# Will this change to a Trainium2 kernel pass its check?

The kernel runs 3 model parts in a row (unet, mamba780, pythia1b) on the 8 cores of one Trainium2 chip. It is written with Tile and Bass and kept as a source tree under src/, which a build step joins into one file. The check builds it, runs it in the instruction-level simulator with the race detector on, and compares the outputs with a reference. The source before the change passes.

## The change

~~~diff
--- a/src/mamba/rows.py
+++ b/src/mamba/rows.py
@@ -1,7 +1,6 @@
 from src.common.exchange import to_rank0
-from src.common.kernel import ACT
+from src.common.kernel import ACT, ALU
 from src.mamba.config import CH, ROWS
-SLICES = tuple((i, n) for i in range(3) for n in range(3))
 def residual(k):
     s, p = k.sb, k.pool
     p.wait_ge(k.sem("un.y"), 4)
@@ -21,36 +20,40 @@
     for m in range(3):
         mm = pe.matmul(bank[:], s["gT"][:, m, 128 * i : 128 * i + 128], s["wor"][:, m, 512 * n : 512 * n + 512], start=(m == 0), stop=(m == 2))
     mm.then_inc(k.sem("mr.pe"), 1)
+def rounded(k, eng, j):
+    eng.wait_ge(k.sem("mr.ea"), 2 * j + 2)
+    eng.wait_ge(k.sem("mr.ed"), j + 1)
 def partial_send(k, j, banks):
-    s, a, p, ev, i = k.sb, k.act, k.pool, k.sem("mr.ev"), BLOCKS[j]
+    s, a, v, p, i = k.sb, k.act, k.dve, k.pool, BLOCKS[j]
     dst = s["pb"][:, j] if j < 2 else s["pb2"][:]
-    a.wait_ge(k.sem("mr.pool"), 1)
+    for eng in (a, v):
+        eng.wait_ge(k.sem("mr.pool"), 1)
     for n in range(3):
-        a.wait_ge(k.sem("mr.pe"), 3 * j + n + 1)
-        a.activation(dst[:, 512 * n : 512 * n + 512], banks[n][:], ACT.Identity, scale=s["rs"][:, i : i + 1]).then_inc(ev, 1)
-    if j == 0:
-        p.wait_ge(k.sem("mg.r24"), 64)
-    p.wait_ge(ev, 3 * j + 3)
+        eng, out = (v, dst[:, 1024:1536]) if n == 2 else (a, dst[:, 512 * n : 512 * n + 512])
+        eng.wait_ge(k.sem("mr.pe"), 3 * j + n + 1)
+        if n == 2:
+            v.tensor_scalar(out, banks[n][:], s["rs"][:, i : i + 1], None, ALU.mult).then_inc(k.sem("mr.ed"), 1)
+        else:
+            a.activation(out, banks[n][:], ACT.Identity, scale=s["rs"][:, i : i + 1]).then_inc(k.sem("mr.ea"), 1)
+    rounded(k, p, j)
     p.remote_dma_broadcast_einops(s["rb"][:, i], dst, remote_sem=k.sem("mr.r"), local_sem=k.sem("mr.l"), rearrange="R (S a) c -> S (R a) c")
 def finish(k, banks):
     s, pe, a = k.sb, k.pe, k.act
     pe.wait_ge(k.sem("mr.r"), 48)
     pe.wait_ge(k.sem("mr.dup"), 1)
-    for g in range(3):
-        group = [(32 * q, i, slice(512 * n, 512 * n + 512)) for q, (i, n) in enumerate(SLICES[4 * g : 4 * g + 4])]
-        for at, i, cols in group:
-            pe.matmul(banks[g][at : at + 32, :], s["pick"][:, 0:32], s["rb"][:, i, cols], start=True, stop=False, tile_position=(0, at))
-        for at, i, cols in group:
-            mm = pe.matmul(banks[g][at : at + 32, :], s["eye_bf"][0:ROWS, 0:32], s["rx"][:, i, cols], start=False, stop=True, tile_position=(0, at))
+    for i in range(3):
+        for lhs, src in ((s["pick"][:, 0:32], s["rb"]), (s["eye_bf"][0:ROWS, 0:32], s["rx"])):
+            for n in range(3):
+                mm = pe.matmul(banks[i][32 * n : 32 * n + 32, :], lhs, src[:, i, 512 * n : 512 * n + 512], start=(src is s["rb"]), stop=(src is s["rx"]),
+                               tile_position=(0, 32 * n))
         mm.then_inc(k.sem("mr.pe"), 1)
-    for g in range(3):
-        rows = 128 if g < 2 else 32
-        a.wait_ge(k.sem("mr.pe"), 10 + g)
-        a.copy(s["yb"][0:rows, g], banks[g][0:rows, :]).then_inc(k.sem("mr.y"), 1)
+    for i in range(3):
+        a.wait_ge(k.sem("mr.pe"), 10 + i)
+        a.copy(s["yb"][0:96, i], banks[i][0:96, :]).then_inc(k.sem("mr.y"), 1)
 def send(k, dram):
-    out = dram.rearrange("(i s a) c -> i s a c", i=3, s=8)
+    out = dram.rearrange("(i s a) c -> s a i c", i=3, s=8)
     def moves(r):
-        return [(out[i, r, :, 512 * n : 512 * n + 512], k.sb["yb"][32 * (x % 4) : 32 * (x % 4) + ROWS, x // 4]) for x, (i, n) in enumerate(SLICES)]
+        return [(out[r, :, :, 512 * n : 512 * n + 512], k.sb["yb"][32 * n : 32 * n + ROWS]) for n in range(3)]
     k.pool.wait_ge(k.sem("mr.y"), 3)
     k.sp.wait_ge(k.sem("mr.y"), 3)
     for dst, src in moves(0):
--- a/src/schedule.py
+++ b/src/schedule.py
@@ -129,55 +129,50 @@
     k.sp.wait_ge(k.sem("mg.r24"), 64)
     stream.issue(k, pythia.L_PO, pythia.last(k))
     m_output.sum24(k, b[6], b[7])
-    for x in (0, 1):
-        rows.partial_pe(k, x, b[3 + x])
     p_norm.mean(k, b[7])
-    rows.partial_pe(k, 2, b[5])
     p_norm.variance(k, b[7])
     load_table(k, EXP)
-    for x in (3, 4, 5):
-        rows.partial_pe(k, x, b[x - 3])
-    m_output.squares_scale(k)
-    rows.partial_send(k, 0, (b[3], b[4], b[5]))
-    rows.partial_send(k, 1, (b[0], b[1], b[2]))
     p_norm.affine(k, 0, "ha")
     p_norm.affine(k, 1, "hm")
     p_output.begin(k)
     p_qkv.project(k, 0, b[7])
-    k.pe.wait_ge(k.sem("mr.ev"), 6)
     p_qkv.project(k, 1, b[0])
     p_qkv.project(k, 2, b[1])
     p_qkv.finish(k, (b[7], b[0], b[1]), b[2])
     p_attention.scores(k, b[2], b[0])
     p_attention.softmax(k, b[0])
     ffn.up(k, b[6], range(0, 4))
-    k.pe.wait_ge(k.sem("mr.ev"), 3)
-    rows.partial_pe(k, 6, b[3])
     k.pe.wait_ge(k.sem("pq.dv"), 4)
     p_attention.turn(k, b[1], b[2])
     p_attention.mix(k, b[7])
-    rows.partial_pe(k, 7, b[4])
-    rows.partial_pe(k, 8, b[5])
-    rows.partial_send(k, 2, (b[3], b[4], b[5]))
     ffn.up(k, b[6], range(4, 8))
     load_table(k, GELU)
     ffn.gelu(k, b[6])
-    k.pe.wait_ge(k.sem("mr.ev"), 9)
     p_output.partial(k, b[0])
-    rows.finish(k, (b[3], b[4], b[5]))
+    m_output.squares_scale(k)
     p_output.send(k, b[0])
+    for x in range(6):
+        rows.partial_pe(k, x, b[1 + x])
+    rows.partial_send(k, 0, (b[1], b[2], b[3]))
+    rows.rounded(k, k.pe, 0)
+    for x in range(6, 9):
+        rows.partial_pe(k, x, b[x - 5])
+    rows.partial_send(k, 1, (b[4], b[5], b[6]))
+    rows.partial_send(k, 2, (b[1], b[2], b[3]))
+    p_output.reduce_dve(k)
+    p_output.rows(k, b[7])
+    rows.rounded(k, k.pe, 1)
+    rows.finish(k, (b[4], b[5], b[6]))
     rows.send(k, y1)
-    p_output.reduce_dve(k)
-    p_output.rows(k, b[2])
     k.sp.wait_ge(k.sem("un.own"), 16)
-    k.sp.wait_ge(k.sem("mo.own"), 16 * 9)
+    k.sp.wait_ge(k.sem("mo.own"), 16 * 3)
     on_rank0_wait(k, "un.rows", GAIN)
-    on_rank0_wait(k, "mo.rows", 9 * GAIN)
+    on_rank0_wait(k, "mo.rows", 3 * GAIN)
     k.pool.wait_ge(k.sem("po.y"), 16)
     k.pool.wait_ge(k.sem("agl"), PIECES * 5)
     k.pool.wait_ge(k.sem("mg.l"), 16 * 8)
     k.pool.wait_ge(k.sem("mr.l"), 16 * 3)
-    sends_done(k, 10)
+    sends_done(k, 4)
 def run(k):
     arena.place(k, unet.PLAN)
     arena.place(k, mamba.PLAN)
~~~

## Review

Nothing is printed yet beyond the change itself. The change moves the row partials behind p_output.partial, splits the drains over two engines and reshapes the final gather. What do the lines of src/mamba/rows.py before the change order and guard?

~~~text
$ cat -n src/mamba/rows.py | sed -n '1,80p'
1	from src.common.exchange import to_rank0
2	from src.common.kernel import ACT
3	from src.mamba.config import CH, ROWS
4	SLICES = tuple((i, n) for i in range(3) for n in range(3))
5	def residual(k):
6	    s, p = k.sb, k.pool
7	    p.wait_ge(k.sem("un.y"), 4)
8	    p.remote_dma_broadcast_einops(s["rx"][:, :, 0:1280], s["xt"][:, 0:3], remote_sem=k.sem("mr.x"), local_sem=k.sem("mg.l"), rearrange="R (S a) i c -> S a i (R c)")
9	def repeat(k):
10	    k.pool.wait_ge(k.sem("mr.x"), 16)
11	    k.pool.tensor_copy(k.sb["rx"][:, :, 1280:CH], k.sb["rx"][:, :, 0:256]).then_inc(k.sem("mr.dup"), 1)
12	def squares_send(k):
13	    s = k.sb
14	    k.pool.wait_ge(k.sem("mg.sq"), 3)
15	    k.pool.remote_dma_broadcast_einops(s["ssg"][:], s["ssq"][:], remote_sem=k.sem("mr.s"), local_sem=k.sem("mg.l"), repeat="R p i -> S p R i")
16	BLOCKS = (2, 1, 0)
17	def partial_pe(k, x, bank):
18	    s, pe, i, n = k.sb, k.pe, BLOCKS[x // 3], x % 3
19	    if x == 0:
20	        pe.wait_ge(k.sem("mg.t"), 4)
21	    for m in range(3):
22	        mm = pe.matmul(bank[:], s["gT"][:, m, 128 * i : 128 * i + 128], s["wor"][:, m, 512 * n : 512 * n + 512], start=(m == 0), stop=(m == 2))
23	    mm.then_inc(k.sem("mr.pe"), 1)
24	def partial_send(k, j, banks):
25	    s, a, p, ev, i = k.sb, k.act, k.pool, k.sem("mr.ev"), BLOCKS[j]
26	    dst = s["pb"][:, j] if j < 2 else s["pb2"][:]
27	    a.wait_ge(k.sem("mr.pool"), 1)
28	    for n in range(3):
29	        a.wait_ge(k.sem("mr.pe"), 3 * j + n + 1)
30	        a.activation(dst[:, 512 * n : 512 * n + 512], banks[n][:], ACT.Identity, scale=s["rs"][:, i : i + 1]).then_inc(ev, 1)
31	    if j == 0:
32	        p.wait_ge(k.sem("mg.r24"), 64)
33	    p.wait_ge(ev, 3 * j + 3)
34	    p.remote_dma_broadcast_einops(s["rb"][:, i], dst, remote_sem=k.sem("mr.r"), local_sem=k.sem("mr.l"), rearrange="R (S a) c -> S (R a) c")
35	def finish(k, banks):
36	    s, pe, a = k.sb, k.pe, k.act
37	    pe.wait_ge(k.sem("mr.r"), 48)
38	    pe.wait_ge(k.sem("mr.dup"), 1)
39	    for g in range(3):
40	        group = [(32 * q, i, slice(512 * n, 512 * n + 512)) for q, (i, n) in enumerate(SLICES[4 * g : 4 * g + 4])]
41	        for at, i, cols in group:
42	            pe.matmul(banks[g][at : at + 32, :], s["pick"][:, 0:32], s["rb"][:, i, cols], start=True, stop=False, tile_position=(0, at))
43	        for at, i, cols in group:
44	            mm = pe.matmul(banks[g][at : at + 32, :], s["eye_bf"][0:ROWS, 0:32], s["rx"][:, i, cols], start=False, stop=True, tile_position=(0, at))
45	        mm.then_inc(k.sem("mr.pe"), 1)
46	    for g in range(3):
47	        rows = 128 if g < 2 else 32
48	        a.wait_ge(k.sem("mr.pe"), 10 + g)
49	        a.copy(s["yb"][0:rows, g], banks[g][0:rows, :]).then_inc(k.sem("mr.y"), 1)
50	def send(k, dram):
51	    out = dram.rearrange("(i s a) c -> i s a c", i=3, s=8)
52	    def moves(r):
53	        return [(out[i, r, :, 512 * n : 512 * n + 512], k.sb["yb"][32 * (x % 4) : 32 * (x % 4) + ROWS, x // 4]) for x, (i, n) in enumerate(SLICES)]
54	    k.pool.wait_ge(k.sem("mr.y"), 3)
55	    k.sp.wait_ge(k.sem("mr.y"), 3)
56	    for dst, src in moves(0):
57	        k.sp.dma_start(out=dst, in_=src).then_inc(k.sem("mo.own"), 16)
58	    to_rank0(k, moves, "mo.rows")
~~~

Nothing is printed yet of the schedule apart from the change. The order of the calls on each engine decides most of the waits. What does src/schedule.py issue in lines 90 to 169 around the moved calls?

~~~text
$ cat -n src/schedule.py | sed -n '90,169p'
90	        m_conv.taps(k, x)
91	    load_table(k, SILU)
92	    for x in range(5):
93	        m_conv.activate(k, x)
94	    ssd.link(k, b[7])
95	    proj.gate(k, b[6], 1, "mg.z", 1)
96	    gate.copy_z(k, 1, b[6])
97	    ssd.turn(k)
98	    ssd.values(k)
99	    k.pe.wait_ge(k.sem("mf.ac"), 16)
100	    proj.gate(k, b[6], 0, "mg.z", 2)
101	    gate.copy_z(k, 0, b[6])
102	    gate.silu(k, 2)
103	    k.pe.wait_ge(k.sem("mf.ac"), 18)
104	    ssd.states(k, b[7], b[0])
105	    for c in (1, 0):
106	        gate.silu(k, c)
107	    ssd.inside(k, 2, b[4])
108	    ssd.carried(k, 2, b[7])
109	    gate.gate(k, 2, b[4])
110	    ssd.inside(k, 1, b[5])
111	    ssd.carried_pe(k, 1, b[0])
112	    ssd.inside(k, 0, b[3])
113	    gate.turn(k, 2, b[6])
114	    ssd.carried_dve(k, 1, b[0])
115	    m_output.partial24(k, b[7])
116	    k.pe.wait_ge(k.sem("mg.t"), 2)
117	    k.pe.wait_ge(k.sem("ms.dv"), 13)
118	    m_output.residual(k, b[4], b[6], b[0])
119	    for c, bank, out in ((1, b[5], b[1]), (0, b[3], b[2])):
120	        gate.gate(k, c, bank)
121	        gate.turn(k, c, out)
122	    rows.squares_send(k)
123	    p_prep.gains(k)
124	    warm(k, 5, k.ps[7])
125	def pythia_layer(k, y1):
126	    b = k.ps
127	    load_table(k, SQRT)
128	    k.sp.wait_ge(k.sem("mo.xp"), 1)
129	    k.sp.wait_ge(k.sem("mg.r24"), 64)
130	    stream.issue(k, pythia.L_PO, pythia.last(k))
131	    m_output.sum24(k, b[6], b[7])
132	    for x in (0, 1):
133	        rows.partial_pe(k, x, b[3 + x])
134	    p_norm.mean(k, b[7])
135	    rows.partial_pe(k, 2, b[5])
136	    p_norm.variance(k, b[7])
137	    load_table(k, EXP)
138	    for x in (3, 4, 5):
139	        rows.partial_pe(k, x, b[x - 3])
140	    m_output.squares_scale(k)
141	    rows.partial_send(k, 0, (b[3], b[4], b[5]))
142	    rows.partial_send(k, 1, (b[0], b[1], b[2]))
143	    p_norm.affine(k, 0, "ha")
144	    p_norm.affine(k, 1, "hm")
145	    p_output.begin(k)
146	    p_qkv.project(k, 0, b[7])
147	    k.pe.wait_ge(k.sem("mr.ev"), 6)
148	    p_qkv.project(k, 1, b[0])
149	    p_qkv.project(k, 2, b[1])
150	    p_qkv.finish(k, (b[7], b[0], b[1]), b[2])
151	    p_attention.scores(k, b[2], b[0])
152	    p_attention.softmax(k, b[0])
153	    ffn.up(k, b[6], range(0, 4))
154	    k.pe.wait_ge(k.sem("mr.ev"), 3)
155	    rows.partial_pe(k, 6, b[3])
156	    k.pe.wait_ge(k.sem("pq.dv"), 4)
157	    p_attention.turn(k, b[1], b[2])
158	    p_attention.mix(k, b[7])
159	    rows.partial_pe(k, 7, b[4])
160	    rows.partial_pe(k, 8, b[5])
161	    rows.partial_send(k, 2, (b[3], b[4], b[5]))
162	    ffn.up(k, b[6], range(4, 8))
163	    load_table(k, GELU)
164	    ffn.gelu(k, b[6])
165	    k.pe.wait_ge(k.sem("mr.ev"), 9)
166	    p_output.partial(k, b[0])
167	    rows.finish(k, (b[3], b[4], b[5]))
168	    p_output.send(k, b[0])
169	    rows.send(k, y1)
~~~

The printed lines show partial_pe at x equal to 0 waiting for mg.t at 4 on the tensor engine before any norm or projection matmul, and line 147 holding b[0] and b[1]. Hazards to open: banks b[0] to b[7] losing waits; gT, wor, rs, pb, pb2, rb, rx and yb outliving their place; shared counts mr.ev, mr.ea, mr.ed, mr.pe; queue order of the sends. The printed lines named the row tiles but not where they lie. The places and lifetimes decide whether the later reads meet another tensor's bytes. Where are gT, wor, rs, pb, pb2, rb, rx, yb, pick and ssg placed or used?

~~~text
$ grep -rnE '"(gT|wor|rs|pb|pb2|rb|rx|yb|pick|ssg|ssq|eye_bf)"' src
src/mamba/output.py:7:    wide, fold, eye, x = bank_a[:].bitcast(BF), bank_b[:].bitcast(BF), s["eye_bf"], s["xrow"]
src/mamba/output.py:39:            mm = pe.matmul(bank[32 * n : 32 * n + 32, :], s["gT24"][:, m], s["wor"][:, m, 512 * n : 512 * n + 512], start=(m == 0), stop=(m == 2),
src/mamba/output.py:46:    p.remote_dma_broadcast_einops(s["ssg24"][:].unsqueeze(2), s["ssq"][128 - LAST : 128, 2:3], repeat="R p i -> S p R i", **how)
src/mamba/output.py:53:    scale(k, k.sb["rs"][:], k.sb["ssg"][:].rearrange("p r i -> p i r"), k.sem("mr.dv"), 2, k.sem("mr.pool"))
src/mamba/output.py:59:            mm = pe.matmul(bank[:, LAST * ch : LAST * ch + LAST], s["r24"][:, h, 128 * ch : 128 * ch + 128], s["pick"][0:96, 32 + 24 * h : 56 + 24 * h],
src/mamba/decay.py:49:    pe.matmul(bank[:, 0 : 128 * n], s["eye_bf"][:], s["mask4"][:, 0 : 128 * n], start=True, stop=False)
src/mamba/rows.py:8:    p.remote_dma_broadcast_einops(s["rx"][:, :, 0:1280], s["xt"][:, 0:3], remote_sem=k.sem("mr.x"), local_sem=k.sem("mg.l"), rearrange="R (S a) i c -> S a i (R c)")
src/mamba/rows.py:11:    k.pool.tensor_copy(k.sb["rx"][:, :, 1280:CH], k.sb["rx"][:, :, 0:256]).then_inc(k.sem("mr.dup"), 1)
src/mamba/rows.py:15:    k.pool.remote_dma_broadcast_einops(s["ssg"][:], s["ssq"][:], remote_sem=k.sem("mr.s"), local_sem=k.sem("mg.l"), repeat="R p i -> S p R i")
src/mamba/rows.py:22:        mm = pe.matmul(bank[:], s["gT"][:, m, 128 * i : 128 * i + 128], s["wor"][:, m, 512 * n : 512 * n + 512], start=(m == 0), stop=(m == 2))
src/mamba/rows.py:26:    dst = s["pb"][:, j] if j < 2 else s["pb2"][:]
src/mamba/rows.py:30:        a.activation(dst[:, 512 * n : 512 * n + 512], banks[n][:], ACT.Identity, scale=s["rs"][:, i : i + 1]).then_inc(ev, 1)
src/mamba/rows.py:34:    p.remote_dma_broadcast_einops(s["rb"][:, i], dst, remote_sem=k.sem("mr.r"), local_sem=k.sem("mr.l"), rearrange="R (S a) c -> S (R a) c")
src/mamba/rows.py:42:            pe.matmul(banks[g][at : at + 32, :], s["pick"][:, 0:32], s["rb"][:, i, cols], start=True, stop=False, tile_position=(0, at))
src/mamba/rows.py:44:            mm = pe.matmul(banks[g][at : at + 32, :], s["eye_bf"][0:ROWS, 0:32], s["rx"][:, i, cols], start=False, stop=True, tile_position=(0, at))
src/mamba/rows.py:49:        a.copy(s["yb"][0:rows, g], banks[g][0:rows, :]).then_inc(k.sem("mr.y"), 1)
src/mamba/rows.py:53:        return [(out[i, r, :, 512 * n : 512 * n + 512], k.sb["yb"][32 * (x % 4) : 32 * (x % 4) + ROWS, x // 4]) for x, (i, n) in enumerate(SLICES)]
src/mamba/gate.py:24:    a.activation(s["sqj"][:], s["mg"][:, c], ACT.Square, accum_out=s["ssq"][:, c : c + 1]).then_inc(k.sem("mg.sq"), 1)
src/mamba/gate.py:30:        mm = pe.transpose(b[:, 128 * m : 128 * m + 128], s["mg"][:, c, 128 * m : 128 * m + 128], s["eye_bf"][:])
src/mamba/gate.py:37:    v.tensor_tensor(s["gT"][:, :, 128 * c : 128 * c + 128], src, gain.to_broadcast([128, 3, 128]), ALU.mult).then_inc(k.sem("mg.t"), 1)
src/mamba/plan.py:10:PLAN += pack("MO", 0, [("wor", (P, 3, CH), BF)])
src/mamba/plan.py:11:PLAN += pack("UG", 0, [("rx", (ROWS, 3, CH), BF), ("r24", (96, 2, CH), BF), ("link", (P, 384), BF), ("put2", (P, 2, 128), BF), ("pb", (P, 2, CH), BF),
src/mamba/plan.py:12:                       ("ssg24", (LAST, 8), F32), ("ssg", (P, 8, 3), F32)])
src/mamba/plan.py:13:PLAN += pack("UG", 9216, [("yb", (P, 3, 512), BF)])
src/mamba/plan.py:15:PLAN += pack("MA", 7680, [("rb", (P, 3, CH), BF)])
src/mamba/plan.py:19:PLAN += pack("UA", 19456, [("wcol", (P, 10), BF), ("pick", (P, 80), BF)])
src/mamba/plan.py:22:PLAN += pack("MA", 0, [("sz", (P, 3, MINE), BF), ("mg", (P, 3, MINE), BF), ("gT", (P, 3, 384), BF), ("sqj", (P, MINE), BF)])
src/mamba/plan.py:28:    ("tot", (P, 18), F32), ("er", (P, 18), F32), ("de", (P, 18), F32), ("et", (P, 18), F32), ("ssq", (P, 3), F32),
src/mamba/plan.py:29:    ("rs", (P, 3), F32), ("rs24", (24, 1), F32), ("pickx", (P, 80), F32)])
src/mamba/plan.py:30:PLAN += pack("UG", 12288, [("pb2", (P, CH), BF)])
src/mamba/plan.py:49:    return [[(k.sb["wor"][:, m], by[:, m]) for m in range(3)]]
src/mamba/ssd.py:23:    b4, b5, eye = k.ps[4][:].bitcast(BF), k.ps[5][:].bitcast(BF), s["eye_bf"]
src/mamba/prep.py:27:    eye, b = s["eye_bf"], bank[:].bitcast(BF)
src/mamba/prep.py:48:    v.tensor_copy(s["pick"][:], s["pickx"][:]).then_inc(dv, 1)
src/mamba/prep.py:53:        v.tensor_scalar(s["dg"][:, i], s["eye_bf"][:], s["tapc"][:, i : i + 1], None, ALU.mult)
src/mamba/prep.py:55:        mm = v.tensor_scalar(s["dskip"][:, m], s["eye_bf"][:], s["skc"][:, m : m + 1], None, ALU.mult)
src/pythia/attention.py:37:    pe.transpose(bank_p[:].bitcast(BF)[:, 0:TOK], s["pe1"][:, 0:PAST], s["eye_bf"][0:TOK, 0:TOK]).then_inc(ap, 1)
src/pythia/prep.py:19:    pe.transpose(b[:, 0:NROWS], s["prow"][:], s["eye_bf"][0:NROWS, 0:NROWS]).then_inc(k.sem("pp.pe"), 1)
src/pythia/prep.py:37:            mm = pe.transpose(bank[:, 128 * i : 128 * i + 128], s["kp"][:, b0 + i, 128 * m : 128 * m + 128], s["eye_bf"][:])
src/common/warm.py:3:        k.pe.matmul(bank[:], k.sb["eye_bf"][:], k.sb["warm"][:])
(47 lines in all)
~~~

The listings named the places: yb at UG 9216, pb2 at UG 12288, rb at MA 7680, gT in MA 0 and wor in MO 0. The neighbours outside the lines the grep printed are still unread. Who else lies on those bytes in src/mamba/plan.py?

~~~text
$ cat -n src/mamba/plan.py | sed -n '1,61p'
1	from concourse import bass
2	from src.common.arena import pack
3	from src.common.kernel import BF, F32, P
4	from src.mamba.config import BC, CH, CHUNKS, DT, EXTRA, LAST, MINE, ROWS, U, WIDTH, Z
5	from src.unet.plan import LOADS as UNET_LOADS
6	KC = CHUNKS + EXTRA
7	PLAN = pack("CONST", 4096, [("tri", (P, 128), F32), ("ones_f", (P, 128), F32), ("mask4", (P, 512), BF), ("mask_f", (P, 512), F32)])
8	PLAN += pack("MW", 0, [("win", (P, KC, WIDTH), BF)])
9	PLAN += pack("CONST", 1632, [("tri_bf", (P, 128), BF), ("dah", (P, 18), BF), ("dal", (P, 18), BF), ("gT24", (P, 3, 32), BF)])
10	PLAN += pack("MO", 0, [("wor", (P, 3, CH), BF)])
11	PLAN += pack("UG", 0, [("rx", (ROWS, 3, CH), BF), ("r24", (96, 2, CH), BF), ("link", (P, 384), BF), ("put2", (P, 2, 128), BF), ("pb", (P, 2, CH), BF),
12	                       ("ssg24", (LAST, 8), F32), ("ssg", (P, 8, 3), F32)])
13	PLAN += pack("UG", 9216, [("yb", (P, 3, 512), BF)])
14	PLAN += pack("UG", 15360, [("p24", (96, 512), BF)])
15	PLAN += pack("MA", 7680, [("rb", (P, 3, CH), BF)])
16	PLAN += pack("UA", 6400, [
17	    ("E", (P, 18, 128), BF), ("vald", (P, 3, MINE), BF), ("vald2", (P, 2, MINE), BF), ("S1", (P, MINE), BF), ("S2", (P, MINE), BF),
18	    ("ysum", (P, 2, MINE), F32)])
19	PLAN += pack("UA", 19456, [("wcol", (P, 10), BF), ("pick", (P, 80), BF)])
20	PLAN += pack("UA", 2560, [("xrow", (LAST, CH), BF), ("xres", (P, 12, LAST), BF)])
21	PLAN += pack("MA", 0, [("sq", (P, CHUNKS, 384), BF)])
22	PLAN += pack("MA", 0, [("sz", (P, 3, MINE), BF), ("mg", (P, 3, MINE), BF), ("gT", (P, 3, 384), BF), ("sqj", (P, MINE), BF)])
23	PLAN += pack("MA", 7680, [("Rb", (P, 384), F32), ("uS", (P, 5, 392), BF), ("valT", (P, 3, 384), BF), ("putT", (P, 384), BF), ("getT", (P, 384), BF)])
24	PLAN += pack("MA", 16992, [
25	    ("dg", (P, 20, 128), BF), ("dskip", (P, 3, 128), BF), ("mvrow", (17, 128), BF), ("trow", (4, 640), BF), ("brow3", (1, 18), BF),
26	    ("gcol", (P, 17), F32), ("tapc", (P, 20), F32), ("b18", (P, 18), F32), ("skc", (P, 3), F32), ("rst", (P, 3), F32),
27	    ("dx", (P, 18), F32), ("dl", (P, 18), F32), ("dt", (P, 18), F32), ("da", (P, 18), F32), ("na", (P, 6), F32), ("nrl", (P, 18), F32),
28	    ("tot", (P, 18), F32), ("er", (P, 18), F32), ("de", (P, 18), F32), ("et", (P, 18), F32), ("ssq", (P, 3), F32),
29	    ("rs", (P, 3), F32), ("rs24", (24, 1), F32), ("pickx", (P, 80), F32)])
30	PLAN += pack("UG", 12288, [("pb2", (P, CH), BF)])
31	FIRST = UNET_LOADS
32	L_Z, L_ZX, L_U, L_UX, L_BC, L_BCX, L_DT, L_DTX, L_O = range(FIRST, FIRST + 9)
33	LOADS = FIRST + 9
34	def _rows(dst, src):
35	    by = src.rearrange("(r q) n -> r q n", q=160)
36	    return [(dst[:, 0:8], src.rearrange("(r q) n -> q r n", q=160)[0:128])] + [(dst[:, 8 + h], by[:, 128 + h : 160 : 2]) for h in range(2)]
37	def _extra(dst, src):
38	    last = src[1408:1440].rearrange("(c h) n -> c h n", h=2)
39	    return [(dst[:, 10], src[1280:1408]), (dst[0:96, 11], src[1440:1536]), (dst[0:16, 12:14], last)]
40	def loads(k):
41	    win, w = k.sb["win"], {x: k.ins[f"mamba780_w_{x}"] for x in ("z", "u", "dt")}
42	    mine = w["u"][:, bass.ds(k.rank(k.sp) * MINE, MINE)]
43	    out = []
44	    for at, n, src in ((Z, MINE, w["z"]), (U, MINE, mine), (BC, 256, w["u"][:, 3072:3328]), (DT, 6, w["dt"])):
45	        out += [_rows(win[:, :, at : at + n], src[0:1280]), _extra(win[:, :, at : at + n], src)]
46	    return out
47	def output_loads(k):
48	    by = k.ins["mamba780_w_o"].rearrange("(m p) n -> p m n", p=128)
49	    return [[(k.sb["wor"][:, m], by[:, m]) for m in range(3)]]
50	def vectors(k):
51	    s, ins = k.sb, {x: k.ins[f"mamba780_{x}"] for x in ("g_a", "taps", "dt_bias", "a_log", "skip", "g_o")}
52	    g, r = ins["g_a"], s["mvrow"]
53	    by = g[0:1280].rearrange("(r q) -> r q", q=160)
54	    out = [(r[0:8, :], by[:, 0:128], False)]
55	    out += [(r[8 + h : 9 + h, :].rearrange("o (r c) -> o r c", r=8), by[:, 128 + h : 160 : 2].unsqueeze(0), True) for h in range(2)]
56	    out += [(r[10:11, :], g[1280:1408].unsqueeze(0), False), (r[11:12, 0:96], g[1440:1536].unsqueeze(0), False)]
57	    out += [(r[12 + h : 13 + h, 0:16], g[1408 + h : 1440 : 2].unsqueeze(0), True) for h in range(2)]
58	    out += [(r[14:17, :], ins["g_o"].rearrange("(m p) -> m p", p=128), False)]
59	    mine = ins["taps"][:, bass.ds(k.rank(k.act) * MINE, MINE)]
60	    out += [(s["trow"][:, 0:384], mine, False), (s["trow"][:, 384:640], ins["taps"][:, 3072:3328], False)]
61	    return out + [(s["brow3"][:, 6 * i : 6 * i + 6], ins[x].unsqueeze(0), False) for i, x in enumerate(("dt_bias", "a_log", "skip"))]
~~~

The listings gave the places of the row tiles in the plan of mamba and nothing of the pythia tiles. A later reader could meet other bytes if a pythia tile is written over gT, wor, rs, rb, rx or pb. What does src/pythia/plan.py place?

~~~text
$ cat -n src/pythia/plan.py | sed -n '1,38p'
1	from src.common.arena import pack
2	from src.common.kernel import BF, F32, P
3	from src.mamba.plan import LOADS as MAMBA_LOADS
4	from src.pythia.config import CHUNKS, HEAD, NROWS, OWN, TOK, UP
5	PLAN = pack("PK", 0, [("kT", (P, 2, TOK, 128), BF), ("pwq", (P, CHUNKS, HEAD), BF), ("pwk", (P, CHUNKS, HEAD), BF), ("pwv", (P, CHUNKS, HEAD), BF),
6	                      ("vp", (P, TOK, HEAD), BF)])
7	PLAN += pack("MA", 0, [("kp", (P, TOK, HEAD), BF)])
8	PLAN += pack("UW", 0, [("wup", (P, CHUNKS, 128 * UP), BF)])
9	PLAN += [("wdown", (P, UP, 2048), BF, "MW", 0), ("pwo", (P, 2, 2048), BF, "MW", 32768)]
10	PLAN += pack("SPARE", 3712, [("prow", (NROWS, 128), BF), ("pcol", (P, NROWS), F32), ("rot", (64, 64), BF)])
11	PLAN += pack("UA", 1280, [("y2row", (TOK, 2048), BF)])
12	PLAN += pack("UA", 6400, [
13	    ("xT", (P, CHUNKS, TOK), BF), ("ha", (P, CHUNKS, TOK), BF), ("hm", (P, CHUNKS, TOK), BF), ("pgain", (P, 4, CHUNKS, TOK), BF), ("pt1", (P, CHUNKS, TOK), BF),
14	    ("xf", (P, OWN, TOK), F32), ("xsq", (P, OWN, TOK), BF), ("xh", (P, OWN, TOK), BF), ("rsb", (P, TOK), F32), ("lnm", (P, TOK), F32), ("lnr", (P, TOK), F32),
15	    ("dgs", (TOK, TOK), F32), ("qk", (P, 2, 2, TOK), BF), ("vT", (P, 2, TOK), F32), ("prod", (P, 2, TOK), F32), ("sS", (P, TOK), F32),
16	    ("pe1", (TOK, 130), BF), ("pT", (P, TOK), BF), ("dg2", (TOK, 2, TOK), F32), ("rp", (P, 2, TOK), F32), ("mixT", (P, 2, TOK), BF),
17	    ("upb", (P, UP, TOK), F32), ("hid", (P, UP, TOK), BF), ("eye8", (P, 128), BF)])
18	PLAN += pack("MA", 0, [("rv", (P, 8, 2 * TOK), F32), ("po", (P, CHUNKS, TOK), F32), ("ysl", (P, 2, TOK), F32),
19	                          ("y2s", (TOK, HEAD), BF), ("smx", (TOK, 4), F32)])
20	L_KP, L_K, L_Q, L_V, L_VP, L_UP0, L_UP1, L_PO, L_DN0, L_DN1 = range(MAMBA_LOADS, MAMBA_LOADS + 10)
21	def _thirds(dst, src, cuts):
22	    return [(dst[:, a:b], src[:, a:b]) for a, b in zip(cuts, cuts[1:])]
23	def _rows(x):
24	    return x.rearrange("(k p) n -> p k n", p=128)
25	def early(k):
26	    past = k.ins["pythia1b_k_past"].rearrange("b o s e -> s (b o) e")
27	    return [_thirds(k.sb["kp"], past, (0, 8, 16, 24))]
28	def resident(k, names):
29	    past = k.ins["pythia1b_v_past"].rearrange("b o s e -> s (b o) e")
30	    return [_thirds(k.sb["vp"], past, (0, 8, 16, 24)) if x == "p" else _thirds(k.sb[f"pw{x}"], _rows(k.ins[f"pythia1b_w_{x}"]), (0, 6, 11, 16)) for x in names]
31	def up(k, half):
32	    cuts = (0, 3, 6, 8) if half == 0 else (8, 11, 14, 16)
33	    return [_thirds(k.sb["wup"], _rows(k.ins["pythia1b_w_up"]), cuts)]
34	def last(k):
35	    o, dn = _rows(k.ins["pythia1b_w_o"]), _rows(k.ins["pythia1b_w_down"])
36	    w = k.sb["pwo"]
37	    out = [[(w[:, 0], o[:, 0]), (w[:, 1, 0:1024], o[:, 1, 0:1024]), (w[:, 1, 1024:2048], o[:, 1, 1024:2048])]]
38	    return out + [_thirds(k.sb["wdown"], dn, cuts) for cuts in ((0, 2, 3, 4), (4, 6, 7, 8))]
~~~

The plans put rv, po, ysl, y2s and smx in MA from byte 0 and gT behind sz and mg, and rb at MA 7680. The orders of p_output.send, reduce_dve and rows now surround the moved partials. Which engines, banks and semaphores do begin, partial, send, reduce_dve and rows use?

~~~text
$ cat -n src/pythia/output.py | sed -n '1,50p'
1	from src.common.kernel import ALU, AXIS
2	from src.common.stream import RING, TURN, ring
3	from src.pythia.config import B_DOWN, B_O, CHUNKS, HEAD, TOK, UP
4	from src.pythia.plan import L_DN0, L_DN1, L_PO
5	def begin(k):
6	    k.dve.tensor_scalar(k.sb["eye8"][:], k.sb["eye"][:], 0.125, None, ALU.mult).then_inc(k.sem("po.dv"), 1)
7	    b = k.sb["pcol"]
8	    k.dve.tensor_tensor(b[:, B_O : B_O + 2], b[:, B_O : B_O + 2], b[:, B_DOWN : B_DOWN + 2], ALU.add).then_inc(k.sem("po.dv"), 1)
9	def partial(k, bank):
10	    s, pe = k.sb, k.pe
11	    pe.wait_ge(k.sem("po.dv"), 1)
12	    pe.wait_ge(k.sem("pn.ac"), 1)
13	    pe.matmul(bank[:, 0 : TOK * CHUNKS], s["eye8"][:], s["xT"][:].rearrange("p c t -> p (c t)"), start=True, stop=False, skip_group_check=True)
14	    pe.wait_ge(ring(k, L_PO), TURN * (L_PO // RING + 1))
15	    pe.wait_ge(k.sem("pa.dv"), 11)
16	    for o in range(CHUNKS):
17	        for m in range(2):
18	            pe.matmul(bank[:, TOK * o : TOK * o + TOK], s["pwo"][:, m, 128 * o : 128 * o + 128], s["mixT"][:, m], start=False, stop=False, skip_group_check=True)
19	    for load in (L_DN0, L_DN1):
20	        pe.wait_ge(ring(k, load), TURN * (load // RING + 1))
21	    pe.wait_ge(k.sem("pf.ac"), 1)
22	    for o in range(CHUNKS):
23	        for j in range(UP):
24	            mm = pe.matmul(bank[:, TOK * o : TOK * o + TOK], s["wdown"][:, j, 128 * o : 128 * o + 128], s["hid"][:, j], start=False,
25	                           stop=(j == UP - 1), skip_group_check=True)
26	    mm.then_inc(k.sem("po.pe"), 1)
27	def send(k, bank):
28	    s, v, p, dv = k.sb, k.dve, k.pool, k.sem("po.dv")
29	    v.wait_ge(k.sem("po.pe"), 1)
30	    v.tensor_copy(s["po"][:].rearrange("p c t -> p (c t)"), bank[:, 0 : TOK * CHUNKS]).then_inc(dv, 1)
31	    p.wait_ge(dv, 3)
32	    p.remote_dma_broadcast_einops(s["rv"][:], s["po"][:].rearrange("p c t -> p (c t)"), remote_sem=k.sem("po.r"), local_sem=k.sem("mg.l"),
33	                                  rearrange="R p (S f) -> S p R f")
34	def reduce_dve(k):
35	    s, v, dv = k.sb, k.dve, k.sem("po.dv")
36	    v.wait_ge(k.sem("po.r"), 16)
37	    v.tensor_reduce(s["ysl"][:].rearrange("p m t -> p (m t)"), s["rv"][:].rearrange("p r f -> p f r"), AXIS.X, ALU.add).then_inc(dv, 1)
38	    v.wait_ge(dv, 4)
39	    bias = s["pcol"][:, B_O : B_O + 2].unsqueeze(2).to_broadcast([128, 2, TOK])
40	    v.tensor_tensor(s["ysl"][:], s["ysl"][:], bias, ALU.add).then_inc(dv, 1)
41	def rows(k, bank):
42	    s, pe, v, p, dv = k.sb, k.pe, k.dve, k.pool, k.sem("po.dv")
43	    pe.wait_ge(dv, 5)
44	    for m in range(2):
45	        mm = pe.transpose(bank[0:TOK, 128 * m : 128 * m + 128], s["ysl"][:, m], s["eye"][:])
46	    mm.then_inc(k.sem("po.pe"), 1)
47	    v.wait_ge(k.sem("po.pe"), 2)
48	    v.tensor_copy(s["y2s"][:], bank[0:TOK, 0:HEAD]).then_inc(dv, 1)
49	    p.wait_ge(dv, 6)
50	    p.remote_dma_broadcast_einops(s["y2row"][:], s["y2s"][:], remote_sem=k.sem("po.y"), local_sem=k.sem("mg.l"), repeat="R p c -> S p (R c)")
~~~

The listing put squares_scale and the 24-row partial in mamba/output.py. squares_scale moves behind p_output.partial and may share counts. Which waits, scratch and engines do lines 28 to 79 use?

~~~text
$ cat -n src/mamba/output.py | sed -n '1,79p'
1	from src.common.kernel import ACT, ALU, AXIS, BF
2	from src.common.stream import RING, TURN, ring
3	from src.mamba.config import EPS, INNER, LAST
4	from src.mamba.plan import L_O
5	def residual(k, bank_a, bank_b, bank_c):
6	    s, pe, a = k.sb, k.pe, k.act
7	    wide, fold, eye, x = bank_a[:].bitcast(BF), bank_b[:].bitcast(BF), s["eye_bf"], s["xrow"]
8	    for ch in range(10):
9	        dst = wide[0:LAST, 128 * ch : 128 * ch + 128] if ch < 8 else fold[0:LAST, 128 * (ch - 8) : 128 * (ch - 7)]
10	        mm = pe.transpose(dst, s["yT"][:, ch, 384 - LAST : 384], eye[:])
11	    mm.then_inc(k.sem("mo.xp"), 1)
12	    by = x[:, 0:1280].rearrange("p (r q) -> p r q", q=160)
13	    a.wait_ge(k.sem("mo.xp"), 1)
14	    a.copy(by[:, :, 0:128], wide[0:LAST, 0:1024].rearrange("p (r q) -> p r q", q=128))
15	    for h in range(2):
16	        a.copy(by[:, :, 128 + h : 160 : 2], fold[0:LAST, 128 * h : 128 * h + 128].rearrange("p (r c) -> p r c", r=8)).then_inc(k.sem("mo.x"), 1)
17	    a.wait_ge(k.sem("mo.x"), 2)
18	    a.copy(x[:, 1280:1536], x[:, 0:256]).then_inc(k.sem("mo.x"), 1)
19	    turned = bank_c[:].bitcast(BF)[:, 0 : 12 * LAST]
20	    pe.wait_ge(k.sem("mo.x"), 3)
21	    for ch in range(12):
22	        mm = pe.transpose(turned[:, LAST * ch : LAST * ch + LAST], x[:, 128 * ch : 128 * ch + 128], eye[0:LAST, 0:LAST])
23	    mm.then_inc(k.sem("mo.xp"), 1)
24	    a.wait_ge(k.sem("mo.xp"), 2)
25	    a.copy(s["xres"][:].rearrange("p c t -> p (c t)"), turned).then_inc(k.sem("mo.x"), 1)
26	def scale(k, out, sums, dv, value, pool):
27	    v = k.dve
28	    v.tensor_reduce(out, sums, AXIS.X, ALU.add).then_inc(dv, 1)
29	    v.wait_ge(dv, value - 1)
30	    v.tensor_scalar(out, out, 1.0 / INNER, EPS, ALU.mult, ALU.add).then_inc(dv, 1)
31	    k.pool.wait_ge(dv, value)
32	    k.pool.tensor_tensor(out, out, k.sb["neghalf"][0 : out.shape[0], 0 : out.shape[1]], ALU.pow).then_inc(pool, 1)
33	def partial24(k, bank):
34	    s, pe, a, p = k.sb, k.pe, k.act, k.pool
35	    pe.wait_ge(ring(k, L_O), TURN * (L_O // RING + 1))
36	    pe.wait_ge(k.sem("mg.t"), 1)
37	    for m in range(3):
38	        for n in range(3):
39	            mm = pe.matmul(bank[32 * n : 32 * n + 32, :], s["gT24"][:, m], s["wor"][:, m, 512 * n : 512 * n + 512], start=(m == 0), stop=(m == 2),
40	                           tile_position=(0, 32 * n))
41	    mm.then_inc(k.sem("mo.pe24"), 1)
42	    a.wait_ge(k.sem("mo.pe24"), 1)
43	    a.copy(s["p24"][:], bank[0:96, :]).then_inc(k.sem("mo.p24"), 1)
44	    how = dict(remote_sem=k.sem("mg.r24"), local_sem=k.sem("mg.l"))
45	    p.wait_ge(k.sem("mg.sq"), 1)
46	    p.remote_dma_broadcast_einops(s["ssg24"][:].unsqueeze(2), s["ssq"][128 - LAST : 128, 2:3], repeat="R p i -> S p R i", **how)
47	    p.wait_ge(k.sem("mo.p24"), 1)
48	    for n in range(3):
49	        dst = s["r24"][:, :, 512 * n : 512 * n + 512]
50	        p.remote_dma_broadcast_einops(dst, s["p24"][32 * n : 32 * n + LAST, :], repeat="R (h a) c -> S (R a) h c", sizes={"h": 2}, **how)
51	def squares_scale(k):
52	    k.dve.wait_ge(k.sem("mr.s"), 16)
53	    scale(k, k.sb["rs"][:], k.sb["ssg"][:].rearrange("p r i -> p i r"), k.sem("mr.dv"), 2, k.sem("mr.pool"))
54	def sum24(k, bank, bank_s):
55	    s, pe, v, dv = k.sb, k.pe, k.dve, k.sem("mo.dv24")
56	    pe.wait_ge(k.sem("mg.r24"), 64)
57	    for ch in range(12):
58	        for h in range(2):
59	            mm = pe.matmul(bank[:, LAST * ch : LAST * ch + LAST], s["r24"][:, h, 128 * ch : 128 * ch + 128], s["pick"][0:96, 32 + 24 * h : 56 + 24 * h],
60	                           start=(h == 0), stop=(h == 1))
61	    mm.then_inc(k.sem("mo.pe24"), 1)
62	    v.wait_ge(k.sem("mg.r24"), 64)
63	    v.tensor_reduce(s["rs24"][:], s["ssg24"][:], AXIS.X, ALU.add).then_inc(dv, 1)
64	    v.wait_ge(dv, 1)
65	    v.tensor_scalar(s["dgs"][:], s["eye"][0:LAST, 0:LAST], s["rs24"][:], None, ALU.mult).then_inc(dv, 1)
66	    pe.wait_ge(dv, 2)
67	    pe.matmul(bank_s[:, 0:LAST], s["ones_f"][0:LAST, :], s["dgs"][:]).then_inc(k.sem("mo.pe24"), 1)
68	    v.wait_ge(k.sem("mo.pe24"), 3)
69	    v.tensor_scalar(s["rsb"][:], bank_s[:, 0:LAST], 1.0 / INNER, EPS, ALU.mult, ALU.add).then_inc(dv, 1)
70	    k.act.wait_ge(dv, 3)
71	    k.act.activation(s["rsb"][:], s["rsb"][:], ACT.Sqrt).then_inc(k.sem("mo.rs"), 1)
72	    v.wait_ge(k.sem("mo.rs"), 1)
73	    v.reciprocal(s["rsb"][:], s["rsb"][:]).then_inc(dv, 1)
74	    v.wait_ge(dv, 4)
75	    y = bank[:, 0 : 12 * LAST].rearrange("p (c t) -> p c t", t=LAST)
76	    v.tensor_tensor(s["xf"][:], y, s["rsb"][:].unsqueeze(1).to_broadcast([128, 12, LAST]), ALU.mult).then_inc(dv, 1)
77	    v.wait_ge(dv, 5)
78	    v.wait_ge(k.sem("mo.x"), 4)
79	    v.tensor_tensor(s["xT"][:, 0:12], s["xf"][:], s["xres"][:], ALU.add).then_inc(dv, 1)
~~~

The norm steps lose the mg.t wait that stood ahead of them. Which engines and waits does src/pythia/norm.py use?

~~~text
$ cat -n src/pythia/norm.py | sed -n '1,43p'
1	from src.common.kernel import ACT, ALU
2	from src.pythia.config import CH, CHUNKS, EPS, OWN, TOK
3	def total(k, src, out):
4	    order = [*range(OWN), *range(CHUNKS - OWN)]
5	    for i, ch in enumerate(order):
6	        mm = k.pe.matmul(out, k.sb["ones_bf"][:], src[:, ch], start=(i == 0), stop=(i == len(order) - 1))
7	    mm.then_inc(k.sem("pn.pe"), 1)
8	def mean(k, bank):
9	    s, v, pe, dv = k.sb, k.dve, k.pe, k.sem("pn.dv")
10	    x, xf = s["xT"][:, 0:OWN], s["xf"]
11	    pe.wait_ge(k.sem("mo.dv24"), 6)
12	    total(k, x, bank[:, 0:TOK])
13	    k.act.wait_ge(k.sem("mo.dv24"), 6)
14	    k.act.copy(s["xT"][:, OWN:CHUNKS], s["xT"][:, 0 : CHUNKS - OWN]).then_inc(k.sem("pn.ac"), 1)
15	    v.wait_ge(k.sem("pn.pe"), 1)
16	    v.tensor_scalar(s["lnm"][:], bank[:, 0:TOK], 1.0 / CH, None, ALU.mult).then_inc(dv, 1)
17	    v.wait_ge(dv, 1)
18	    v.tensor_tensor(xf[:], x, s["lnm"][:].unsqueeze(1).to_broadcast([128, OWN, TOK]), ALU.subtract).then_inc(dv, 1)
19	    v.wait_ge(dv, 2)
20	    v.tensor_tensor(s["xsq"][:], xf[:], xf[:], ALU.mult).then_inc(dv, 1)
21	def variance(k, bank):
22	    s, v, dv = k.sb, k.dve, k.sem("pn.dv")
23	    k.pe.wait_ge(dv, 3)
24	    total(k, s["xsq"], bank[:, TOK : 2 * TOK])
25	    v.wait_ge(k.sem("pn.pe"), 2)
26	    v.tensor_scalar(s["lnr"][:], bank[:, TOK : 2 * TOK], 1.0 / CH, EPS, ALU.mult, ALU.add).then_inc(dv, 1)
27	    k.act.wait_ge(dv, 4)
28	    k.act.activation(s["lnr"][:], s["lnr"][:], ACT.Sqrt).then_inc(k.sem("pn.ac"), 1)
29	    v.wait_ge(k.sem("pn.ac"), 2)
30	    v.reciprocal(s["lnr"][:], s["lnr"][:]).then_inc(dv, 1)
31	    v.wait_ge(dv, 5)
32	    v.tensor_tensor(s["xh"][:], s["xf"][:], s["lnr"][:].unsqueeze(1).to_broadcast([128, OWN, TOK]), ALU.mult).then_inc(dv, 1)
33	def affine(k, i, out):
34	    s, v, done = k.sb, k.dve, k.sem(("pn.h", "pn.m")[i])
35	    x, t, h = s["xh"], s["pt1"], s[out]
36	    v.wait_ge(k.sem("pg.dv"), 4)
37	    v.wait_ge(k.sem("pn.dv"), 6)
38	    if i:
39	        v.wait_ge(k.sem("pn.h"), 4)
40	    for n, (a, b) in enumerate(((0, OWN), (OWN, CHUNKS))):
41	        v.tensor_tensor(t[:, a:b], x[:, 0 : b - a], s["pgain"][:, 2 * i, a:b], ALU.mult).then_inc(done, 1)
42	        v.wait_ge(done, 2 * n + 1)
43	        v.tensor_tensor(h[:, a:b], t[:, a:b], s["pgain"][:, 2 * i + 1, a:b], ALU.add).then_inc(done, 1)
~~~

The printed schedule showed line 147 holding b[0] and b[1] for the old row banks. The changed order lets the projections write them directly. Which waits does src/pythia/qkv.py hold before and after its matmuls?

~~~text
$ cat -n src/pythia/qkv.py | sed -n '1,28p'
1	from src.common.kernel import ALU
2	from src.common.stream import RING, TURN, ring
3	from src.pythia.config import B_K, B_Q, B_V, CHUNKS, ROT, TOK
4	from src.pythia.plan import L_K, L_Q, L_V
5	WEIGHTS = (("pwq", L_Q), ("pwk", L_K), ("pwv", L_V))
6	def project(k, i, bank):
7	    s, pe = k.sb, k.pe
8	    w, load = WEIGHTS[i]
9	    pe.wait_ge(k.sem("pn.h"), 4)
10	    pe.wait_ge(ring(k, load), TURN * (load // RING + 1))
11	    for m in range(2):
12	        for ch in range(CHUNKS):
13	            mm = pe.matmul(bank[:, TOK * m : TOK * m + TOK], s[w][:, ch, 128 * m : 128 * m + 128], s["ha"][:, ch], start=(ch == 0), stop=(ch == 15))
14	    mm.then_inc(k.sem("pq.pe"), 1)
15	def finish(k, banks, bank_r):
16	    s, v, pe, qp, dv = k.sb, k.dve, k.pe, k.sem("pq.pe"), k.sem("pq.dv")
17	    qk = s["qk"]
18	    def biased(out, i, col):
19	        v.wait_ge(qp, 1 + i)
20	        bias = s["pcol"][:, col : col + 2].unsqueeze(2).to_broadcast([128, 2, TOK])
21	        return v.tensor_tensor(out, banks[i][:, 0 : 2 * TOK].rearrange("p (m t) -> p m t", m=2), bias, ALU.add)
22	    biased(qk[:, 0], 0, B_Q).then_inc(dv, 1)
23	    biased(qk[:, 1], 1, B_K).then_inc(dv, 1)
24	    pe.wait_ge(dv, 2)
25	    pe.matmul(bank_r[0 : 2 * ROT, 0 : 2 * TOK], s["rot"][:], qk[0 : 2 * ROT, :, 0, :]).then_inc(qp, 1)
26	    v.wait_ge(qp, 4)
27	    v.tensor_copy(qk[0 : 2 * ROT, :, 0, :], bank_r[0 : 2 * ROT, 0 : 2 * TOK].rearrange("p (i t) -> p i t", i=2)).then_inc(dv, 1)
28	    biased(s["vT"][:], 2, B_V).then_inc(dv, 1)
~~~

The search listing put an increment of mg.t in line 37 of gate.py. The banks b[1] and b[2] are the last outputs of the turn. Which engine reads them, and which tiles does src/mamba/gate.py read late?

~~~text
$ cat -n src/mamba/gate.py | sed -n '1,37p'
1	from src.common.kernel import ACT, ALU, BF
2	from src.mamba.config import MINE
3	def copy_z(k, c, bank):
4	    k.act.wait_ge(k.sem("mj.pe"), 9 - c)
5	    k.act.wait_ge(k.sem("mn.pool"), 1)
6	    k.act.activation(k.sb["sz"][:, c], bank[:, 0:MINE], ACT.Identity, scale=k.sb["rst"][:, c : c + 1]).then_inc(k.sem("mg.z"), 1)
7	def silu(k, c):
8	    k.act.wait_ge(k.sem("mg.z"), 3 - c)
9	    k.act.activation(k.sb["sz"][:, c], k.sb["sz"][:, c], ACT.Silu).then_inc(k.sem("mg.ac"), 1)
10	def gate(k, c, bank):
11	    s, v, a = k.sb, k.dve, k.act
12	    v.wait_ge(k.sem("ms.pe"), 10 - 2 * c)
13	    v.wait_ge(k.sem("mg.ac"), 3 - c)
14	    y = bank[:, 0:MINE]
15	    if c:
16	        v.wait_ge(k.sem("ms.dv"), 14 - c)
17	        v.tensor_tensor(s["ysum"][:, c - 1], y, s["ysum"][:, c - 1], ALU.add).then_inc(k.sem("mg.dv"), 1)
18	        v.wait_ge(k.sem("mg.dv"), 3 - c)
19	        y = s["ysum"][:, c - 1]
20	    v.tensor_tensor(s["mg"][:, c], y, s["sz"][:, c], ALU.mult).then_inc(k.sem("mg.out"), 1)
21	    a.wait_ge(k.sem("mg.out"), 3 - c)
22	    if c < 2:
23	        a.wait_ge(k.sem("mg.sq"), 2 - c)
24	    a.activation(s["sqj"][:], s["mg"][:, c], ACT.Square, accum_out=s["ssq"][:, c : c + 1]).then_inc(k.sem("mg.sq"), 1)
25	def turn(k, c, bank):
26	    s, pe, v, n = k.sb, k.pe, k.dve, 3 - c
27	    b = bank[:].bitcast(BF)
28	    pe.wait_ge(k.sem("mg.out"), n)
29	    for m in range(3):
30	        mm = pe.transpose(b[:, 128 * m : 128 * m + 128], s["mg"][:, c, 128 * m : 128 * m + 128], s["eye_bf"][:])
31	    mm.then_inc(k.sem("mg.pe"), 1)
32	    v.wait_ge(k.sem("mg.pe"), n)
33	    src = b[:, 0:384].rearrange("p (m t) -> p m t", m=3)
34	    gain = s["gcol"][:, 14:17].unsqueeze(2)
35	    if c == 2:
36	        v.tensor_tensor(s["gT24"][:, :, 0:24], src[:, :, 104:128], gain.to_broadcast([128, 3, 24]), ALU.mult).then_inc(k.sem("mg.t"), 1)
37	    v.tensor_tensor(s["gT"][:, :, 128 * c : 128 * c + 128], src, gain.to_broadcast([128, 3, 128]), ALU.mult).then_inc(k.sem("mg.t"), 1)
~~~

PE steps reach b[1] and b[2] first through pn.h, whose increments are on DVE behind mg.t. The schedule and ordering lines leave open whether a later increment of an engine proves its earlier reads complete, which decides b[1] and b[2] without the mg.t wait. Which lines in docs/trainium-docs name the race detector or how one engine completes its own instructions?

~~~text
$ grep -rnE 'race detector|race_detector|detect_race|complete[sd]? in (issue |program )?order|same engine|same-engine' docs/trainium-docs
(library or docs, not printed)
~~~

The previous lines left open whether a later DVE increment proves an earlier DVE read complete. The grep in docs pointed to engines/02-vector-engine.md around line 325. What does that section say of order within DVE?

~~~text
$ cat -n docs/trainium-docs/engines/02-vector-engine.md | sed -n '318,360p'
(library or docs, not printed)
~~~

DVE reads before a later DVE increment are likely covered. Unread are the split of the reshaped remote_dma and the race rule for reads. Does the check accept the changed kernel?

## Verdict

1. The change moves the row partials behind p_output.partial, splits the drains between ACT (mr.ea) and DVE (mr.ed), and gathers three wide moves.
2. Memory: gT lies behind sz and mg, past rv, po, ysl, y2s and smx, which start MA. rb starts at MA 7680. pb2 and yb lie over r24, whose reads in sum24 precede the partials on PE.
3. Remote writes of rb lost Pool's mg.r24 wait. Pool now waits for mr.ea and mr.ed, which follow mr.pe, after PE's wait in sum24 line 56. rv still follows mr.s on DVE.
4. Banks: p_output.partial waits on PE for pa.dv 11 and pf.ac before the row partials reuse banks; rounded(0) frees b[1] to b[3], rounded(1) frees b[4] to b[6].
5. The heaviest risk is b[1] and b[2], read by DVE in gate.turn: PE's mg.t wait at 4 now comes after project and finish write them. pn.h and pq.dv come later on DVE, which likely covers its earlier reads; the detector's rule was not read.
6. Counts: mr.ea has 2 per block, mr.ed 1; mo.own 3, mo.rows 3. No cycle was found: mr.pool precedes the drains, po.r precedes reduce.
7. Open: the split of the three-dimensional remote_dma.

Forecast: passes.

## The check

~~~text
tile_stack_unet_mamba780_pythia1b.py: 36 modules, 1795 lines
Relative error of output 0 in the simulator: 2.764e-03
Relative error of output 1 in the simulator: 4.705e-03
Relative error of output 2 in the simulator: 5.471e-03
1 passed
~~~

## What the pass rests on

The check passed with relative errors 2.764e-03, 4.705e-03 and 5.471e-03, so the change is accepted; it did not show which wait carries that. Block 2 of the partials reuses b[1] to b[3], the banks of block 0. Does removing the PE wait between them make the check fail?

rows.rounded(k, k.pe, 0) in src/schedule.py makes PE wait for mr.ea at 2 and mr.ed at 1 before partial_pe for x 6 to 8 overwrites b[1], b[2] and b[3]. ACT reads b[1] and b[2], and DVE reads b[3], in partial_send for block 0. Without that wait PE's next matmuls have no order after these reads, since rounded(k, k.pe, 1) comes later and mr.pe orders only the reads after the matmuls. The race detector should report PE against ACT or DVE on one of these banks.

~~~diff
--- a/src/schedule.py
+++ b/src/schedule.py
@@ -154,7 +154,6 @@
     for x in range(6):
         rows.partial_pe(k, x, b[1 + x])
     rows.partial_send(k, 0, (b[1], b[2], b[3]))
-    rows.rounded(k, k.pe, 0)
     for x in range(6, 9):
         rows.partial_pe(k, x, b[x - 5])
     rows.partial_send(k, 1, (b[4], b[5], b[6]))
~~~

The check should fail with a data race from the race detector, a RaceCondition or PsumBankConflict, between a PE matmul of src/mamba/rows.py and the ACT or DVE drain of bank1, bank2 or bank3.

~~~text
tile_stack_unet_mamba780_pythia1b.py: 36 modules, 1794 lines
E   concourse.bass_interp.WorkerRaceCondition: Worker process crashed during simulation: 1 (exit code 1), 2 (exit code 1), 3 (exit code 1), 4 (exit code 1), 5 (exit code 1), 6 (exit code 1), 7 (exit code 1), 8 (exit code 1)
E   Worker 1 raised bass_rust.PsumBankConflict: PSUM bank conflict (core 0): PE WRITE(bank1) and the earlier Activation READ(bank1) both use PSUM bank 1, partitions 0-31, and nothing orders them: the earlier instruction is Activation instruction #140 and engine PE is only synchronized with Activation instructions through #139. Two engines may not access one 2048-byte PSUM bank within the same 32-partition quadrant at the same time, reads included and whether or not their bytes overlap (here partitions 0-127 on Activation and 0-127 on PE): the bank is one single-ported RAM per partition and the hardware does not arbitrate. On trn2 the NEFF runs to completion and NRT reports TRAINIUM_NC_ERROR_TYPE_PSUM_COLLISION (NRT_EXEC_COMPLETED_WITH_ERR, code 1004), a colliding read can return corrupted data and a colliding Activation or DVE write is mostly dropped; measured for every pairing of a PE write, an Activation read or write and a DVE read or write in one block, clean across quadrants and across banks. Order the two with a semaphore wait, or put them on different banks. (neuron-cc's sched
E   Prior Instruction I-3150 : ACT Activation wait:S[mr_pe]>=1 out=[dt.bfloat16@timed_kernel/pb_159_set:[[3072, 128], [1, 512]]] in=[dt.float32@bank1_set:[[512, 128], [1, 512]], 0, dt.float32@timed_kernel/rs_206_set+2:[[3, 128], [1, 1]], 0] func=ActivationFunctionType.Identity  update:S[mr_ea]++1 layer=timed_kernel
E   Current Instruction I-3158 :  PE Matmult out=[dt.float32@bank1_set:[[512, 128], [1, 512]]] in=[dt.bfloat16@timed_kernel/wor_154_set:[[4608, 128], [1, 512]], dt.bfloat16@timed_kernel/gT_178_set:[[1152, 128], [1, 128]]] start_tensor_calc=True stop_tensor_calc=False tile_size=(128, 128) tile_position=(0, 0)  layer=timed_kernel
E   Prior READ AP: PhysicalAccessPattern(ap=[[512, 128], [1, 512]], offset=0, dtype=dt.float32, dynamic_ap_info=None, memref='bank1', memsetref='bank1_set', shape_register=None, bass_ap=None)
E   Current WRITE AP: PhysicalAccessPattern(ap=[[512, 128], [1, 512]], offset=0, dtype=dt.float32, dynamic_ap_info=None, memref='bank1', memsetref='bank1_set', shape_register=None, bass_ap=None)
E   Prior Instruction Traceback:
E     File "test_sim_stack_unet_mamba780_pythia1b.py", line 1161, in test_tile_stack_unet_mamba780_pythia1b
E       _rtest()
E     File "test_sim_stack_unet_mamba780_pythia1b.py", line 867, in test_tile_stack_unet_mamba780_pythia1b
E       _ret = tile_stack_unet_mamba780_pythia1b_kernel(tc, ins, outs)
E     File "src/main.py:9, in tile_stack_unet_mamba780_pythia1b_kernel
E       schedule__run(common_kernel__Kernel(tc, ins, outs))
E     File "src/schedule.py:187, in schedule__run
E       schedule__pythia_layer(k, y1)
E     File "src/schedule.py:156, in schedule__pythia_layer
E       mamba_rows__partial_send(k, 0, (b[1], b[2], b[3]))
E     File "src/mamba/rows.py:37, in mamba_rows__partial_send
E       a.activation(out, banks[n][:], common_kernel__ACT.Identity, scale=s["rs"][:, i : i + 1]).then_inc(k.sem("mr.ea"), 1)
E   Current Instruction Traceback:
E     File "test_sim_stack_unet_mamba780_pythia1b.py", line 1161, in test_tile_stack_unet_mamba780_pythia1b
E       _rtest()
E     File "test_sim_stack_unet_mamba780_pythia1b.py", line 867, in test_tile_stack_unet_mamba780_pythia1b
E       _ret = tile_stack_unet_mamba780_pythia1b_kernel(tc, ins, outs)
E     File "src/main.py:9, in tile_stack_unet_mamba780_pythia1b_kernel
E       schedule__run(common_kernel__Kernel(tc, ins, outs))
E     File "src/schedule.py:187, in schedule__run
E       schedule__pythia_layer(k, y1)
E     File "src/schedule.py:158, in schedule__pythia_layer
E       mamba_rows__partial_pe(k, x, b[x - 5])
E     File "src/mamba/rows.py:21, in mamba_rows__partial_pe
E       mm = pe.matmul(bank[:], s["gT"][:, m, 128 * i : 128 * i + 128], s["wor"][:, m, 512 * n : 512 * n + 512], start=(m == 0), stop=(m == 2))
E   (The other workers' errors are in this exception's `raised`, and on stderr.)
1 failed
~~~

## Why

In src/schedule.py, block 2 of the partials writes b[1], b[2] and b[3], which block 0 filled before. rows.rounded(k, k.pe, 0) makes PE wait for mr.ea at 2 and mr.ed at 1, so the ACT and DVE drains of block 0 come first. The changed kernel passed; with that call removed, worker 1 raised PsumBankConflict on bank 1, between PE's write and ACT's read in Activation #140, with PE synchronized only through #139. The runs do not isolate the wait on b[4] to b[6], the DVE read of b[3], the later mg.t wait for gate.turn's b[1] and b[2], or the reshaped moves. Where PE's partial matmuls refilled a PSUM bank that another engine had drained, the kernel held with a wait ordering the refill after the drain and failed with block 0's waits removed.

Read before the verdict: src/mamba/rows.py:1-80, src/schedule.py:90-169, src/mamba/plan.py:1-61, src/pythia/plan.py:1-38, src/pythia/output.py:1-50, src/mamba/output.py:1-79, src/pythia/norm.py:1-43, src/pythia/qkv.py:1-28, src/mamba/gate.py:1-37, docs/trainium-docs/engines/02-vector-engine.md:318-360.
